# Will this change to a Trainium2 kernel pass its check?

The kernel runs 3 model parts in a row (pe, gru, lumina) on the 8 cores of one Trainium2 chip. It is written with Tile and Bass and kept as a source tree under src/, which a build step joins into one file. The check builds it, runs it in the instruction-level simulator with the race detector on, and compares the outputs with a reference. The source before the change passes.

## The change

~~~diff
--- a/src/common/rope.py
+++ b/src/common/rope.py
@@ -1,23 +1,23 @@
 from src.common.names import ALU, P
-def tables(k, jobs, wide, banks):
-    nc, sb = k.nc, k.sb
-    turned, copied = {}, {}
-    for g, (angles, out) in enumerate(jobs):
+class Tables:
+    def __init__(self, wide, banks):
+        self.wide, self.banks, self.turned, self.copied = wide, banks, {}, {}
+    def add(self, k, angles, out):
+        nc, sb, g = k.nc, k.sb, len(self.copied)
         n, slot = angles.shape[1], 4 * (g % 2)
-        k.pool.after(k.pe, turned.get(g - 2))
+        k.pool.after(k.pe, self.turned.get(g - 2))
         for h in range(2):
             src = angles.unsqueeze(3).broadcast_to([P, n, 32, 2])
-            spread = k.pool.mark(nc.gpsimd.tensor_copy(wide[:, slot : slot + n, h], src))
-        ps = sb.bank_bf(banks[g % 2])
+            spread = k.pool.mark(nc.gpsimd.tensor_copy(self.wide[:, slot : slot + n, h], src))
+        ps = sb.bank_bf(self.banks[g % 2])
         k.pe.after(k.pool, spread)
-        k.pe.after(k.act, copied.get(g - 2))
+        k.pe.after(k.act, self.copied.get(g - 2))
         for t in range(n):
-            src = wide[:, slot + t].rearrange("p h i two -> p (h i two)")
+            src = self.wide[:, slot + t].rearrange("p h i two -> p (h i two)")
             inst = nc.tensor.transpose(ps[:, t * P : (t + 1) * P], src, sb.k_ident[:, :])
-        turned[g] = k.pe.mark(inst)
-        k.act.after(k.pe, turned[g])
-        copied[g] = k.act.mark(nc.scalar.copy(out, ps[:, 0 : n * P].rearrange("p (t c b) -> p t c b", c=8, b=16)))
-    return copied[len(jobs) - 1]
+        self.turned[g] = k.pe.mark(inst)
+        k.act.after(k.pe, self.turned[g])
+        self.copied[g] = k.act.mark(nc.scalar.copy(out, ps[:, 0 : n * P].rearrange("p (t c b) -> p t c b", c=8, b=16)))
 class Turn:
     cos = sin = done = turned = None
 def rotate(k, raw, raw_mark, n, cos, sin, bank, bank_free, t1, t2, before, outs, adder):
--- /dev/null
+++ b/src/common/warm.py
@@ -0,0 +1,5 @@
+def warm(k, bank, count):
+    rhs = k.sb.k_mats[:, :, :].rearrange("p a b -> p (a b)")
+    for _ in range(count):
+        k.nc.tensor.matmul(k.sb.bank(bank), lhsT=k.sb.k_ident[:, :], rhs=rhs, start=True, stop=True)
+
--- a/src/lumina/enter.py
+++ b/src/lumina/enter.py
@@ -43,8 +43,10 @@
     for line, mark in free:
         k.pe.after(line, mark)
     batch.done(k.pool)
-    jobs = [(sb.l_angn[:, i], out[:, :].rearrange("p (c s b) -> p s c b", s=2, b=16)) for i, out in enumerate((sb.l_cosT, sb.l_sinT))]
-    return rope.tables(k, jobs, sb.l_angx, BANKS_ANGLES)
+    tables = rope.Tables(sb.l_angx, BANKS_ANGLES)
+    for i, out in enumerate((sb.l_cosT, sb.l_sinT)):
+        tables.add(k, sb.l_angn[:, i], out[:, :].rearrange("p (c s b) -> p s c b", s=2, b=16))
+    return tables.copied[1]
 def blank(k):
     nc, sb = k.nc, k.sb
     nc.vector.memset(sb.l_qa[64:128, :, :], 0.0)
--- a/src/pe/first.py
+++ b/src/pe/first.py
@@ -2,6 +2,7 @@
 from src.pe import norm, project
 from src.pe.config import CHUNKS, TILES, columns
 LAST = {3: 0, 7: 1, 9: 2}
+IDLE = {1: 3, 2: 3, 3: 3, 6: 2, 7: 3, 9: 2}
 def blank(k):
     nc, sb = k.nc, k.sb
     k.pool.chain(nc.gpsimd.memset(sb.pe_va[:, :, 64:192], 1.0))
@@ -11,15 +12,14 @@
     sb = k.sb
     n, p = norm.Norm(), project.Chunks()
     loads.consts.done(k.pe)
-    loads.angles.done(k.pool)
     jobs = [(sb.pe_angn[:, i, c[0] : c[0] + c[1]], columns(out, c)) for c in CHUNKS for i, out in enumerate((sb.pe_cosT, sb.pe_sinT))]
-    tables = rope.tables(k, jobs, sb.pe_angx, (4, 5))
+    tables = rope.Tables(sb.pe_angx, (4, 5))
     norm.stats(k, n, 0, loads.x[0])
     norm.rows(k, n, 0)
     norm.stats(k, n, 1, loads.x[1])
     norm.rows(k, n, 1)
     norm.scale(k, n, 0)
-    norm.turn(k, n, 0, (0, 1))
+    norm.turn(k, n, 0, (0, 1), project.BANK_SPARE, 10)
     marks = {}
     for t in range(2, TILES + 4):
         if t < TILES:
@@ -27,12 +27,15 @@
             norm.rows(k, n, t)
         if t - 1 < TILES:
             norm.scale(k, n, t - 1)
-            norm.turn(k, n, t - 1, (0, 1))
+            norm.turn(k, n, t - 1, (0, 1), project.BANK_SPARE, IDLE.get(t - 1, 0))
         if t == 3:
             scaled, bias = project.fold(k, loads.qkv, loads.early)
+            loads.angles.done(k.pool)
+        if 3 <= t < 9:
+            tables.add(k, *jobs[t - 3])
         i = LAST.get(t - 3)
         if i is not None:
-            project.turn(k, p, i, CHUNKS[i], tables, k.dve if i == 2 else k.pool)
+            project.turn(k, p, i, CHUNKS[i], tables.copied[2 * i + 1], k.dve if i == 2 else k.pool)
             project.values(k, p, i, CHUNKS[i], marks[i][2], bias)
         i = LAST.get(t - 1)
         if i is not None:
--- a/src/pe/layer.py
+++ b/src/pe/layer.py
@@ -12,24 +12,24 @@
         self.x = [Batch(tc, f"x{t}") for t in range(TILES)]
 def start(k):
     loads = Loads(k)
+    load.x_tiles(k, loads.x)
+    consts.load(k, loads.consts)
+    load.projection_weights(k, loads.qkv)
+    vectors.load_early(k, loads.early)
     load.angles(k, loads.angles)
-    consts.load(k, loads.consts)
-    load.x_tiles(k, loads.x)
-    vectors.load_early(k, loads.early)
-    load.projection_weights(k, loads.qkv)
     vectors.load_late(k, loads.late)
     return loads
 def run(k):
     nc, sb = k.nc, k.sb
     loads = start(k)
     loads.x[TILES - 1].done(k.sp)
-    for key, out, in_ in (*load.output_weights(k), *load.up_weights(k), *load.down_weights(k)[:5]):
+    for key, out, in_ in (*load.output_weights(k), *load.up_weights(k), *load.down_weights(k)[:4]):
         k.stream.push(key, out, in_)
     projected = first.run(k, loads)
     for which in range(2):
         k.sp.after(projected.turns[2, which].adder, projected.turns[2, which].done)
     load.own_rows(k, loads.own)
-    for key, out, in_ in load.down_weights(k)[5:]:
+    for key, out, in_ in load.down_weights(k)[4:]:
         k.stream.push(key, out, in_, [(k.dve, k.norms.rows[TILES - 1])])
     s = attention.run(k, projected)
     cols = vectors.turn(k, loads.late, 0, s.max_ring.read[s.max_ring.count - 2])
--- a/src/pe/load.py
+++ b/src/pe/load.py
@@ -6,7 +6,7 @@
         batches[t].load(k.nc.sync, k.sb.pe_x[:, t], k.ins["pe_x"][t * 128 : (t + 1) * 128, :])
 def angles(k, batch):
     for i, name in enumerate(("pe_cos", "pe_sin")):
-        batch.load(k.nc.gpsimd, k.sb.pe_angn[:, i], k.ins[name][:, :].rearrange("(t p) d -> p t d", p=128))
+        batch.load(k.nc.scalar, k.sb.pe_angn[:, i], k.ins[name][:, :].rearrange("(t p) d -> p t d", p=128))
 def own_rows(k, batch):
     nc, sb = k.nc, k.sb
     x = k.ins["pe_x"][:, :].rearrange("(i c b) d -> c i b d", c=8, b=16)
--- a/src/pe/norm.py
+++ b/src/pe/norm.py
@@ -1,4 +1,5 @@
 from src.common import consts
+from src.common.warm import warm
 from src.common.names import ALU, P
 from src.pe.config import CHUNKS, EPS, KC
 class Norm:
@@ -22,17 +23,18 @@
     nc, sb, slot = k.nc, k.sb, t % 3
     k.dve.after(k.pool, s.roots[t])
     k.dve.after(k.dve, s.stats[t])
-    k.dve.after(k.pe, s.turned.get(t - 2))
+    k.dve.after(k.pe, s.turned.get(t - 4))
     s.rows[t] = k.dve.mark(
-        nc.vector.tensor_scalar(out=sb.pe_hn[:, t % 2], in0=sb.pe_x[:, t], scalar1=sb.v_mv[:, slot, 0:1], scalar2=sb.v_rs[:, slot : slot + 1], op0=ALU.subtract, op1=ALU.mult)
+        nc.vector.tensor_scalar(out=sb.pe_hn[:, t % 4], in0=sb.pe_x[:, t], scalar1=sb.v_mv[:, slot, 0:1], scalar2=sb.v_rs[:, slot : slot + 1], op0=ALU.subtract, op1=ALU.mult)
     )
-def turn(k, s, t, banks):
+def turn(k, s, t, banks, spare, idle):
     nc, sb, bank = k.nc, k.sb, banks[t % 2]
     ps = sb.bank_bf(bank).rearrange("p (k t) -> p k t", k=KC)
+    warm(k, spare, idle)
     k.pe.after(k.dve, s.rows[t])
     k.pe.after(k.act, s.copied.get(t - 2))
     for c in range(KC):
-        inst = nc.tensor.transpose(ps[:, c], sb.pe_hn[:, t % 2, c:1024:KC], sb.k_ident[:, :])
+        inst = nc.tensor.transpose(ps[:, c], sb.pe_hn[:, t % 4, c:1024:KC], sb.k_ident[:, :])
     s.turned[t] = k.pe.mark(inst)
     first, blocks, at, n, _, _ = CHUNKS[min(t // 4, 2)]
     dst = sb.pe_hT[:, :, at : at + n].rearrange("p k (c i b) -> p k i c b", c=8, i=blocks)[:, :, t - first]
--- a/src/pe/plan.py
+++ b/src/pe/plan.py
@@ -1,7 +1,7 @@
 from src.common.names import BF, F32, P
 W_QKV, W_O, W_UP, W_DN, A0 = 4096, 10240, 26624, 92160, 157696
 X_TILES = W_DN + 45056
-DN_HEAD = 20
+DN_HEAD = 16
 ROWS = (
     ("w_qkv", W_QKV, (P, 3, 8, P), BF, "start", "qkv"),
     ("w_o", W_O, (P, 8, 1024), BF, "start", "wo"),
@@ -10,7 +10,7 @@
     ("w_dn_tail", W_DN + DN_HEAD * 2048, (P, 32 - DN_HEAD, 1024), BF, "att", "down"),
     ("pe_x", X_TILES, (P, 10, 1024), BF, "start", "qkv"),
     ("pe_hT", A0, (P, 8, 1280), BF, "start", "qkv"),
-    ("pe_hn", A0 + 20480, (P, 2, 1024), BF, "start", "qkv"),
+    ("pe_hn", W_DN + 32768, (P, 4, 1024), BF, "start", "qkv"),
     ("pe_qb", A0 + 24576, (P, 2, 512), BF, "start", "qkv"),
     ("pe_t1", A0 + 26624, (P, 2, 512), BF, "start", "qkv"),
     ("pe_t2", W_DN + 40960, (P, 2, 512), BF, "start", "qkv"),
--- a/src/pe/project.py
+++ b/src/pe/project.py
@@ -1,7 +1,7 @@
 from src.common import rope
 from src.common.names import ACT, ALU, P
 from src.pe.config import CHUNKS, KC
-BANK_Q, BANK_K, BANKS_TURN, BANKS_V = 2, 3, (4, 5), (6, 7)
+BANK_Q, BANK_K, BANKS_TURN, BANK_V, BANK_SPARE = 2, 3, (4, 5), 6, 7
 def fold(k, weights, early):
     nc, sb = k.nc, k.sb
     weights.done(k.pe)
@@ -41,8 +41,8 @@
         for c in range(KC):
             inst = nc.tensor.matmul(ps, lhsT=sb.w_qkv[:, which, c], rhs=sb.pe_hT[:, c, t0 : t0 + n], start=(c == 0), stop=(c == KC - 1))
         marks.append(k.pe.mark(inst))
-    ps = sb.bank(BANKS_V[i % 2])[:, 0:n]
-    k.pe.after(k.dve, s.values.get(i - 2))
+    ps = sb.bank(BANK_V)[:, 0:n]
+    k.pe.after(k.dve, s.values.get(i - 1))
     for t in range(n // P):
         for c in range(KC):
             at = t0 + t * P
@@ -74,7 +74,7 @@
 def values(k, s, i, chunk, mark, bias):
     nc, sb = k.nc, k.sb
     _, _, t0, n, _, _ = chunk
-    ps = sb.bank(BANKS_V[i % 2])[:, 0:n].rearrange("p (t f) -> p t f", f=P)
+    ps = sb.bank(BANK_V)[:, 0:n].rearrange("p (t f) -> p t f", f=P)
     a, tiles = t0 // P, n // P
     k.dve.after(k.pe, mark)
     k.dve.after(k.act, bias)
~~~

## Review

The diff moves pe_hn from A0 + 20480 to W_DN + 32768 with four slots and lowers DN_HEAD from 20 to 16 in src/pe/plan.py. Which rows of the plan lie on bytes W_DN + 32768 to W_DN + 40960, and for which phases do they live there?

~~~text
$ cat -n src/pe/plan.py | sed -n '1,70p'
1	from src.common.names import BF, F32, P
2	W_QKV, W_O, W_UP, W_DN, A0 = 4096, 10240, 26624, 92160, 157696
3	X_TILES = W_DN + 45056
4	DN_HEAD = 20
5	ROWS = (
6	    ("w_qkv", W_QKV, (P, 3, 8, P), BF, "start", "qkv"),
7	    ("w_o", W_O, (P, 8, 1024), BF, "start", "wo"),
8	    ("w_up", W_UP, (P, 8, 8, 512), BF, "start", "up"),
9	    ("w_dn", W_DN, (P, DN_HEAD, 1024), BF, "start", "down"),
10	    ("w_dn_tail", W_DN + DN_HEAD * 2048, (P, 32 - DN_HEAD, 1024), BF, "att", "down"),
11	    ("pe_x", X_TILES, (P, 10, 1024), BF, "start", "qkv"),
12	    ("pe_hT", A0, (P, 8, 1280), BF, "start", "qkv"),
13	    ("pe_hn", A0 + 20480, (P, 2, 1024), BF, "start", "qkv"),
14	    ("pe_qb", A0 + 24576, (P, 2, 512), BF, "start", "qkv"),
15	    ("pe_t1", A0 + 26624, (P, 2, 512), BF, "start", "qkv"),
16	    ("pe_t2", W_DN + 40960, (P, 2, 512), BF, "start", "qkv"),
17	    ("pe_cvb", A0 + 28672, (P, P), F32, "start", "qkv"),
18	    ("pe_qa", A0 + 29184, (P, 2, 1280), BF, "start", "att"),
19	    ("pe_ka", A0 + 34304, (P, 2, 1280), BF, "start", "att"),
20	    ("pe_va", A0 + 39424, (P, 10, 256), BF, "start", "att"),
21	    ("pe_cosT", A0 + 44544, (P, 1280), BF, "start", "qkv"),
22	    ("pe_sinT", A0 + 47104, (P, 1280), BF, "start", "qkv"),
23	    ("pe_mixall", A0 + 49664, (P, 8, 160), BF, "start", "wo"),
24	    ("v_bqkv", A0 + 53504, (1, 3, P), BF, "start", "qkv"),
25	    ("pe_angn", A0 + 52224, (P, 2, 10, 32), BF, "start", "qkv"),
26	    ("pe_angx", W_DN + 43008, (P, 8, 2, 32, 2), BF, "start", "qkv"),
27	    ("pe_PT0", A0, (P, 10, 512), BF, "att", "att"),
28	    ("pe_PT1", A0 + 10240, (P, 10, 512), BF, "att", "att"),
29	    ("pe_m2", A0 + 20480, (P, 2, 8, 2), F32, "att", "att"),
30	    ("pe_m1", A0 + 20608, (P, 2, 8), F32, "att", "att"),
31	    ("pe_ln", A0 + 20672, (P, 512), F32, "att", "att"),
32	    ("pe_rl", A0 + 22720, (P, 512), F32, "att", "att"),
33	    ("pe_mix", A0 + 24768, (P, 8, 160), BF, "att", "wo"),
34	    ("pe_xo", A0 + 44544, (P, 2, 1024), BF, "att", "att"),
35	    ("pe_xT", A0 + 52224, (P, 8, 160), BF, "att", "wo"),
36	    ("pe_x2", A0, (P, 8, 160), F32, "wo", "down"),
37	    ("pe_x2b", A0 + 5120, (P, 8, 160), BF, "wo", "wo"),
38	    ("pe_c", A0 + 7680, (P, 8, 160), F32, "wo", "wo"),
39	    ("pe_sq", A0 + 12800, (P, 8, 160), BF, "wo", "wo"),
40	    ("pe_h2", A0 + 15360, (P, 8, 160), BF, "wo", "up"),
41	    ("pe_rstd", A0 + 17920, (P, 2, 160), F32, "wo", "wo"),
42	    ("pe_hid", A0 + 29184, (P, 32, 160), BF, "up", "down"),
43	    ("pe_y0", A0 + 19200, (P, 8, 160), BF, "down", "gru_out"),
44	    ("pe_y0n", A0 + 21760, (P, 2, 1024), BF, "down", "gru"),
45	)
~~~

On those offsets pe_hn (4 x 1024 x 2 = 8192 bytes) fills W_DN + 32768 to 40960, between a 16-row w_dn and pe_t2, on bytes that w_dn_tail takes from "att" on, after pe_hn's last phase "qkv". Hazards: tail weights overwriting pe_hn, the fifth down weight's placement, warm matmuls in bank 7, one V bank, table counts, load order. What in src/pe/layer.py orders the tail pushes, and after which marks?

~~~text
$ cat -n src/pe/layer.py | sed -n '1,60p'
1	from src.common import consts, tables, vectors
2	from src.common.lines import Batch
3	from src.gru import layer as gru_layer
4	from src.lumina import layer as lumina_layer
5	from src.pe import attention, first, load, mlp, output
6	from src.pe.config import TILES
7	class Loads:
8	    def __init__(self, k):
9	        tc = k.tc
10	        self.early, self.late, self.consts, self.qkv = (Batch(tc, n) for n in ("early", "late", "consts", "qkv"))
11	        self.angles, self.own = Batch(tc, "angles"), Batch(tc, "own")
12	        self.x = [Batch(tc, f"x{t}") for t in range(TILES)]
13	def start(k):
14	    loads = Loads(k)
15	    load.angles(k, loads.angles)
16	    consts.load(k, loads.consts)
17	    load.x_tiles(k, loads.x)
18	    vectors.load_early(k, loads.early)
19	    load.projection_weights(k, loads.qkv)
20	    vectors.load_late(k, loads.late)
21	    return loads
22	def run(k):
23	    nc, sb = k.nc, k.sb
24	    loads = start(k)
25	    loads.x[TILES - 1].done(k.sp)
26	    for key, out, in_ in (*load.output_weights(k), *load.up_weights(k), *load.down_weights(k)[:5]):
27	        k.stream.push(key, out, in_)
28	    projected = first.run(k, loads)
29	    for which in range(2):
30	        k.sp.after(projected.turns[2, which].adder, projected.turns[2, which].done)
31	    load.own_rows(k, loads.own)
32	    for key, out, in_ in load.down_weights(k)[5:]:
33	        k.stream.push(key, out, in_, [(k.dve, k.norms.rows[TILES - 1])])
34	    s = attention.run(k, projected)
35	    cols = vectors.turn(k, loads.late, 0, s.max_ring.read[s.max_ring.count - 2])
36	    x_mark = output.own_transposed(k, loads.own, (2, 3), (s.max_ring.read[s.max_ring.count - 1],) * 2)
37	    h2 = output.run(k, x_mark, s)
38	    tables.use(k, tables.GELU)
39	    act, x2_mark = mlp.up(k, h2)
40	    tables.use(k, tables.GATES)
41	    for line in (k.act, k.dve):
42	        k.x.departed(line, k.x.sent)
43	    gru_layer.prefetch(k)
44	    lumina_layer.prefetch_early(k)
45	    entry = gru_layer.Entry(k, gru_layer.small_loads(k, [(k.pe, k.wo_done)]))
46	    return mlp.down(k, act, x2_mark, entry.chunk), entry
~~~

With the diff, pe_hn lies below pe_t2, and w_dn_tail would start at W_DN + 32768 with DN_HEAD 16. From the diff's hunk in src/pe/first.py: in which order do norm, tables, project.turn, project.values and the projection stand, and which tile index does each take?

~~~text
$ cat -n src/pe/first.py | sed -n '1,60p'
1	from src.common import rope
2	from src.pe import norm, project
3	from src.pe.config import CHUNKS, TILES, columns
4	LAST = {3: 0, 7: 1, 9: 2}
5	def blank(k):
6	    nc, sb = k.nc, k.sb
7	    k.pool.chain(nc.gpsimd.memset(sb.pe_va[:, :, 64:192], 1.0))
8	    k.pool.chain(nc.gpsimd.memset(sb.pe_qa[64:128, :, :], 0.0))
9	    return k.pool.chain(nc.gpsimd.memset(sb.pe_ka[64:128, :, :], 1.0))
10	def run(k, loads):
11	    sb = k.sb
12	    n, p = norm.Norm(), project.Chunks()
13	    loads.consts.done(k.pe)
14	    loads.angles.done(k.pool)
15	    jobs = [(sb.pe_angn[:, i, c[0] : c[0] + c[1]], columns(out, c)) for c in CHUNKS for i, out in enumerate((sb.pe_cosT, sb.pe_sinT))]
16	    tables = rope.tables(k, jobs, sb.pe_angx, (4, 5))
17	    norm.stats(k, n, 0, loads.x[0])
18	    norm.rows(k, n, 0)
19	    norm.stats(k, n, 1, loads.x[1])
20	    norm.rows(k, n, 1)
21	    norm.scale(k, n, 0)
22	    norm.turn(k, n, 0, (0, 1))
23	    marks = {}
24	    for t in range(2, TILES + 4):
25	        if t < TILES:
26	            norm.stats(k, n, t, loads.x[t])
27	            norm.rows(k, n, t)
28	        if t - 1 < TILES:
29	            norm.scale(k, n, t - 1)
30	            norm.turn(k, n, t - 1, (0, 1))
31	        if t == 3:
32	            scaled, bias = project.fold(k, loads.qkv, loads.early)
33	        i = LAST.get(t - 3)
34	        if i is not None:
35	            project.turn(k, p, i, CHUNKS[i], tables, k.dve if i == 2 else k.pool)
36	            project.values(k, p, i, CHUNKS[i], marks[i][2], bias)
37	        i = LAST.get(t - 1)
38	        if i is not None:
39	            marks[i] = project.products(k, p, i, CHUNKS[i], [(k.act, n.copied[t - 1]), (k.dve, scaled)])
40	            project.raw(k, p, i, CHUNKS[i][3], marks[i])
41	    k.norms, p.blank = n, blank(k)
42	    return p
~~~

The diff turns BANKS_V (6, 7) into one BANK_V 6 plus BANK_SPARE 7 and waits on values of i - 1 in src/pe/project.py. Which engine writes and reads the V bank there, and what waits stand in turn and values?

~~~text
$ cat -n src/pe/project.py | sed -n '1,80p'
1	from src.common import rope
2	from src.common.names import ACT, ALU, P
3	from src.pe.config import CHUNKS, KC
4	BANK_Q, BANK_K, BANKS_TURN, BANKS_V = 2, 3, (4, 5), (6, 7)
5	def fold(k, weights, early):
6	    nc, sb = k.nc, k.sb
7	    weights.done(k.pe)
8	    early.done(k.pe)
9	    ps, pv = sb.bank(BANK_Q), sb.bank(BANK_K)[:, 0:P]
10	    for i in range(2):
11	        for c in range(KC):
12	            nc.tensor.matmul(ps[:, i : i + 1], lhsT=sb.w_qkv[:, i, c], rhs=sb.v_ba[:, c : c + 1], start=(c == 0), stop=False)
13	        inst = nc.tensor.matmul(ps[:, i : i + 1], lhsT=sb.v_bqkv[:, i], rhs=sb.k_ones[0:1, 0:1], start=False, stop=True)
14	    qk = k.pe.mark(inst)
15	    for c in range(KC):
16	        nc.tensor.matmul(pv, lhsT=sb.v_ba[:, c : c + 1].broadcast_to([P, P]), rhs=sb.w_qkv[:, 2, c], start=(c == 0), stop=False)
17	    v = k.pe.mark(nc.tensor.matmul(pv, lhsT=sb.k_ones[0:1, :], rhs=sb.v_bqkv[:, 2], start=False, stop=True))
18	    early.done(k.dve)
19	    gains = k.dve.mark(nc.vector.tensor_copy(sb.v_gaf[:, :], sb.v_ga[:, :]))
20	    k.dve.after(k.pe, qk)
21	    nc.vector.tensor_copy(sb.v_cqk[:, :], ps[:, 0:2])
22	    k.act.after(k.pe, v)
23	    bias = k.act.mark(nc.scalar.copy(sb.pe_cvb[:, :], pv))
24	    k.dve.after(k.pe, v)
25	    k.dve.after(k.dve, gains)
26	    for c in range(KC):
27	        inst = nc.vector.tensor_scalar_mul(sb.w_qkv[:, :, c], sb.w_qkv[:, :, c], sb.v_gaf[:, c : c + 1])
28	    return k.dve.mark(inst), bias
29	class Chunks:
30	    def __init__(self):
31	        self.raw, self.turns, self.values = {}, {}, {}
32	def products(k, s, i, chunk, ready):
33	    nc, sb = k.nc, k.sb
34	    _, _, t0, n, _, _ = chunk
35	    for line, mark in ready:
36	        k.pe.after(line, mark)
37	    marks = []
38	    for which, bank in enumerate((BANK_Q, BANK_K)):
39	        ps = sb.bank(bank)[:, 0:n]
40	        k.pe.after(k.act, s.raw.get((i - 1, which)))
41	        for c in range(KC):
42	            inst = nc.tensor.matmul(ps, lhsT=sb.w_qkv[:, which, c], rhs=sb.pe_hT[:, c, t0 : t0 + n], start=(c == 0), stop=(c == KC - 1))
43	        marks.append(k.pe.mark(inst))
44	    ps = sb.bank(BANKS_V[i % 2])[:, 0:n]
45	    k.pe.after(k.dve, s.values.get(i - 2))
46	    for t in range(n // P):
47	        for c in range(KC):
48	            at = t0 + t * P
49	            inst = nc.tensor.matmul(ps[:, t * P : (t + 1) * P], lhsT=sb.pe_hT[:, c, at : at + P], rhs=sb.w_qkv[:, 2, c], start=(c == 0), stop=(c == KC - 1))
50	    marks.append(k.pe.mark(inst))
51	    return marks
52	def raw(k, s, i, n, marks):
53	    for which, bank in enumerate((BANK_Q, BANK_K)):
54	        k.act.after(k.pe, marks[which])
55	        before = s.turns.get((i - 1, which))
56	        if before:
57	            k.act.after(k.pool, before.cos)
58	        s.raw[i, which] = k.act.mark(
59	            k.nc.scalar.activation(out=k.sb.pe_qb[:, which, 0:n], in_=k.sb.bank(bank)[:, 0:n], func=ACT.Identity, bias=k.sb.v_cqk[:, which : which + 1], scale=1.0)
60	        )
61	def turn(k, s, i, chunk, tables, adder):
62	    sb = k.sb
63	    _, _, t0, n, _, _ = chunk
64	    cols = slice(t0, t0 + n)
65	    k.pool.after(k.act, tables)
66	    k.dve.after(k.act, tables)
67	    for which, dst in enumerate((sb.pe_qa, sb.pe_ka)):
68	        outs = [(slice(0, 64), dst[0:64, 0, cols]), (slice(64, 128), dst[0:64, 1, cols])]
69	        before = s.turns.get((i - 1, which))
70	        s.turns[i, which] = rope.rotate(
71	            k, sb.pe_qb[:, which, 0:n], (k.act, s.raw[i, which]), n, sb.pe_cosT[:, cols], sb.pe_sinT[:, cols], BANKS_TURN[which],
72	            (k.dve, before.sin if before else None), sb.pe_t1[:, which, 0:n], sb.pe_t2[:, which, 0:n], before, outs, adder,
73	        )
74	def values(k, s, i, chunk, mark, bias):
75	    nc, sb = k.nc, k.sb
76	    _, _, t0, n, _, _ = chunk
77	    ps = sb.bank(BANKS_V[i % 2])[:, 0:n].rearrange("p (t f) -> p t f", f=P)
78	    a, tiles = t0 // P, n // P
79	    k.dve.after(k.pe, mark)
80	    k.dve.after(k.act, bias)
~~~

The three files show project.turn passing BANKS_TURN (4, 5), the banks of the tables, to rope.rotate with a bank_free mark of None for i = 0; raw(0) stands at t = 4, table jobs 2 and 3 at t = 5 and 6, turn(0) at t = 6. In rotate, what does PE wait for before it writes banks 4 and 5, and who reads them?

~~~text
$ cat -n src/common/rope.py | sed -n '1,60p'
1	from src.common.names import ALU, P
2	def tables(k, jobs, wide, banks):
3	    nc, sb = k.nc, k.sb
4	    turned, copied = {}, {}
5	    for g, (angles, out) in enumerate(jobs):
6	        n, slot = angles.shape[1], 4 * (g % 2)
7	        k.pool.after(k.pe, turned.get(g - 2))
8	        for h in range(2):
9	            src = angles.unsqueeze(3).broadcast_to([P, n, 32, 2])
10	            spread = k.pool.mark(nc.gpsimd.tensor_copy(wide[:, slot : slot + n, h], src))
11	        ps = sb.bank_bf(banks[g % 2])
12	        k.pe.after(k.pool, spread)
13	        k.pe.after(k.act, copied.get(g - 2))
14	        for t in range(n):
15	            src = wide[:, slot + t].rearrange("p h i two -> p (h i two)")
16	            inst = nc.tensor.transpose(ps[:, t * P : (t + 1) * P], src, sb.k_ident[:, :])
17	        turned[g] = k.pe.mark(inst)
18	        k.act.after(k.pe, turned[g])
19	        copied[g] = k.act.mark(nc.scalar.copy(out, ps[:, 0 : n * P].rearrange("p (t c b) -> p t c b", c=8, b=16)))
20	    return copied[len(jobs) - 1]
21	class Turn:
22	    cos = sin = done = turned = None
23	def rotate(k, raw, raw_mark, n, cos, sin, bank, bank_free, t1, t2, before, outs, adder):
24	    nc, sb, r = k.nc, k.sb, Turn()
25	    r.adder = adder
26	    ps = sb.bank(bank)[:, 0:n]
27	    for line in (k.pe, k.pool):
28	        line.after(*raw_mark)
29	    k.pe.after(*bank_free)
30	    r.turned = k.pe.mark(nc.tensor.matmul(ps, lhsT=sb.k_turn[:, :], rhs=raw, start=True, stop=True))
31	    if before:
32	        k.pool.after(before.adder, before.done)
33	        k.dve.after(before.adder, before.done)
34	    r.cos = k.pool.mark(nc.gpsimd.tensor_mul(t1, raw, cos))
35	    k.dve.after(k.pe, r.turned)
36	    r.sin = k.dve.mark(nc.vector.tensor_mul(t2, ps, sin))
37	    adder.after(k.pool, r.cos)
38	    adder.after(k.dve, r.sin)
39	    for rows, dst in outs:
40	        inst = adder.e.tensor_tensor(out=dst, in0=t1[rows], in1=t2[rows], op=ALU.add)
41	        r.done = k.pool.chain(inst) if adder is k.pool else k.dve.mark(inst)
42	    return r
~~~

The src/pe/first.py loop puts norm.turn(t - 1) ahead of the new table job at each t. In src/pe/norm.py, which ACT, DVE and Pool marks does each part wait for, and could one of them make PE wait for an ACT instruction as late as the copy of table job 2 or 3?

~~~text
$ cat -n src/pe/norm.py | sed -n '1,50p'
1	from src.common import consts
2	from src.common.names import ALU, P
3	from src.pe.config import CHUNKS, EPS, KC
4	class Norm:
5	    def __init__(self):
6	        self.stats, self.roots, self.rows, self.turned, self.copied = {}, {}, {}, {}, {}
7	def stats(k, s, t, x_batch):
8	    nc, sb, slot = k.nc, k.sb, t % 3
9	    x = sb.pe_x[:, t]
10	    x_batch.done(k.dve)
11	    nc.vector.bn_stats(sb.v_st[:, slot, 0], x[:, 0:512])
12	    m = k.dve.mark(nc.vector.bn_stats(sb.v_st[:, slot, 1], x[:, 512:1024]))
13	    k.dve.after(k.dve, m)
14	    s.stats[t] = k.dve.mark(nc.vector.bn_aggr(sb.v_mv[:, slot], sb.v_st[:, slot].rearrange("p a b -> p (a b)")))
15	def rows(k, s, t):
16	    nc, sb, slot = k.nc, k.sb, t % 3
17	    rs = sb.v_rs[:, slot : slot + 1]
18	    k.pool.after(k.dve, s.stats[t])
19	    k.pool.chain(nc.gpsimd.tensor_scalar_add(rs, sb.v_mv[:, slot, 1:2], EPS))
20	    s.roots[t] = k.pool.mark(consts.inverse_root(k, rs, 1))
21	def scale(k, s, t):
22	    nc, sb, slot = k.nc, k.sb, t % 3
23	    k.dve.after(k.pool, s.roots[t])
24	    k.dve.after(k.dve, s.stats[t])
25	    k.dve.after(k.pe, s.turned.get(t - 2))
26	    s.rows[t] = k.dve.mark(
27	        nc.vector.tensor_scalar(out=sb.pe_hn[:, t % 2], in0=sb.pe_x[:, t], scalar1=sb.v_mv[:, slot, 0:1], scalar2=sb.v_rs[:, slot : slot + 1], op0=ALU.subtract, op1=ALU.mult)
28	    )
29	def turn(k, s, t, banks):
30	    nc, sb, bank = k.nc, k.sb, banks[t % 2]
31	    ps = sb.bank_bf(bank).rearrange("p (k t) -> p k t", k=KC)
32	    k.pe.after(k.dve, s.rows[t])
33	    k.pe.after(k.act, s.copied.get(t - 2))
34	    for c in range(KC):
35	        inst = nc.tensor.transpose(ps[:, c], sb.pe_hn[:, t % 2, c:1024:KC], sb.k_ident[:, :])
36	    s.turned[t] = k.pe.mark(inst)
37	    first, blocks, at, n, _, _ = CHUNKS[min(t // 4, 2)]
38	    dst = sb.pe_hT[:, :, at : at + n].rearrange("p k (c i b) -> p k i c b", c=8, i=blocks)[:, :, t - first]
39	    k.act.after(k.pe, s.turned[t])
40	    s.copied[t] = k.act.mark(nc.scalar.copy(dst, ps.rearrange("p k (c b) -> p k c b", b=16)))
~~~

The layer hunk pushes the tail weights on k.stream with marks and the norm files use mark, after and chain. Where are these methods and the stream's push defined, so that the semantics of a mark and the queue of the pushes can be read?

~~~text
$ grep -rnE 'def (mark|after|chain|push|done|load|departed|bank|bank_bf|down_weights|up_weights|pump)\(|^class |k\.stream|\.norms\b' src
src/main.py:11:class Kern:
src/pe/first.py:41:    k.norms, p.blank = n, blank(k)
src/pe/norm.py:4:class Norm:
src/pe/output.py:29:        k.stream.wait(k.pe, f"w_o{i}")
src/pe/layer.py:7:class Loads:
src/pe/layer.py:27:        k.stream.push(key, out, in_)
src/pe/layer.py:33:        k.stream.push(key, out, in_, [(k.dve, k.norms.rows[TILES - 1])])
src/pe/mlp.py:15:            k.stream.wait(k.pe, f"w_up{j // 4}")
src/pe/mlp.py:37:                    k.stream.wait(k.pe, f"w_dn{j // 4}")
src/pe/project.py:29:class Chunks:
src/pe/attention.py:6:class State:
src/pe/load.py:22:def up_weights(k):
src/pe/load.py:25:def down_weights(k):
src/gru/output.py:11:        k.stream.wait(k.pe, f"g_w_o{i}")
src/gru/layer.py:9:            k.stream.push(key, out, in_, [(k.pe, mark)])
src/gru/layer.py:16:class Entry:
src/gru/steps.py:6:class Steps:
src/gru/steps.py:76:        k.stream.wait(k.pe, f"g_w_in{i}")
src/gru/steps.py:82:        k.stream.wait(k.pe, f"g_w_back{i}")
src/common/arena.py:16:class Arena:
src/common/arena.py:31:    def bank(self, first, count=1):
src/common/arena.py:33:    def bank_bf(self, first, count=1):
src/common/lines.py:1:class Line:
src/common/lines.py:7:    def mark(self, inst):
src/common/lines.py:11:    def chain(self, inst):
src/common/lines.py:15:    def after(self, line, value):
src/common/lines.py:19:class Batch:
src/common/lines.py:22:    def load(self, engine, out, in_):
src/common/lines.py:26:    def done(self, line):
src/common/stream.py:2:class Stream:
src/common/stream.py:8:    def push(self, key, out, in_, free=()):
src/common/results.py:2:class Rows:
src/common/consts.py:19:def load(k, batch):
src/common/rope.py:21:class Turn:
src/common/exchange.py:1:class Exchange:
src/common/exchange.py:23:    def departed(self, line, sent):
src/common/softmax.py:2:class Pass:
src/build.py:43:class Module:
src/build.py:158:def load(name):
src/lumina/output.py:12:        k.stream.wait(k.pe, f"l_w_o{i}")
(48 lines in all)
~~~

The grep put mark, chain, after and Batch in src/common/lines.py. In rotate, PE waits for raw_mark and bank_free, the latter None for i = 0, and norm.turn(5) waits for copied[3] of t = 4: none of these waits names copied[2] or copied[3] of the tables. Does after wait for just the given count, or for more?

~~~text
$ cat -n src/common/lines.py | sed -n '1,45p'
1	class Line:
2	    def __init__(self, tc, engine, name):
3	        self.e, self.name = engine, name
4	        self.sem = tc.alloc_semaphore(f"line_{name}")
5	        self.n = 0
6	        self.seen = {}
7	    def mark(self, inst):
8	        inst.then_inc(self.sem, 1)
9	        self.n += 1
10	        return self.n
11	    def chain(self, inst):
12	        value = self.mark(inst)
13	        self.after(self, value)
14	        return value
15	    def after(self, line, value):
16	        if value and self.seen.get(line.name, 0) < value:
17	            self.e.wait_ge(line.sem, value)
18	            self.seen[line.name] = value
19	class Batch:
20	    def __init__(self, tc, name):
21	        self.name, self.sem, self.n = name, tc.alloc_semaphore(f"batch_{name}"), 0
22	    def load(self, engine, out, in_):
23	        engine.dma_start(out=out, in_=in_).then_inc(self.sem, 16)
24	        self.n += 16
25	        return self
26	    def done(self, line):
27	        if line.seen.get(self.name, 0) < self.n:
28	            line.e.wait_ge(self.sem, self.n)
29	            line.seen[self.name] = self.n
~~~

The grep showed bank and bank_bf in src/common/arena.py lines 31 and 33. Do bank(4) and bank_bf(4) give the same PSUM bytes, and how do the phases of the plan rows place SBUF tiles?

~~~text
$ cat -n src/common/arena.py | sed -n '1,60p'
1	from src.common.names import BF, F32, P
2	FIRST, END = 16512, 229344
3	BANK = 512
4	STAGES = ("start", "qkv", "att", "wo", "up", "down", "gru", "gru_out", "l_in", "l_qkv", "l_att", "l_wo", "l_ff", "l_down", "end")
5	WIDTH = {BF: 2, F32: 4}
6	def row_bytes(shape, dtype):
7	    n = WIDTH[dtype]
8	    for d in shape[1:]:
9	        n *= d
10	    return n
11	def clash(a, b):
12	    (_, at_a, shape_a, type_a, from_a, to_a), (_, at_b, shape_b, type_b, from_b, to_b) = a, b
13	    bytes_meet = at_a < at_b + row_bytes(shape_b, type_b) and at_b < at_a + row_bytes(shape_a, type_a)
14	    stage = STAGES.index
15	    return bytes_meet and stage(from_a) <= stage(to_b) and stage(from_b) <= stage(to_a)
16	class Arena:
17	    def __init__(self, nc, rows):
18	        self.rows = list(rows)
19	        for i, a in enumerate(self.rows):
20	            assert a[1] % 32 == 0 and FIRST + a[1] + row_bytes(a[2], a[3]) <= END, a
21	            for b in self.rows[:i]:
22	                assert not clash(a, b), (a, b)
23	        self._whole = {}
24	        for name, at, shape, dtype, _, _ in self.rows:
25	            self._whole[name] = nc.alloc_sbuf_tensor_at(name, list(shape), dtype, offset=FIRST + at)
26	            setattr(self, name, self._whole[name])
27	        self._psum = nc.alloc_psum_tensor("psum_banks", [P, 8 * BANK], F32)
28	    def whole(self, names):
29	        shapes = {name: shape for name, _, shape, _, _, _ in self.rows}
30	        return [*(self._whole[n][tuple(slice(None) for _ in shapes[n])] for n in names), self._psum[:, :]]
31	    def bank(self, first, count=1):
32	        return self._psum[:, first * BANK : (first + count) * BANK]
33	    def bank_bf(self, first, count=1):
34	        return self.bank(first, count).bitcast(BF)
~~~

The layer file waits on k.sp for the turns of chunk 2 before the tail pushes, and the grep put push in src/common/stream.py line 8. On which engine's queue does push start the load, and which semaphore does it wait for, so that the tail may not overwrite pe_hn?

~~~text
$ cat -n src/common/stream.py | sed -n '1,40p'
1	LANES = 6
2	class Stream:
3	    def __init__(self, tc, sp):
4	        self.sp = sp
5	        self.sems = [tc.alloc_semaphore(f"stream_{i}") for i in range(LANES)]
6	        self.count = 0
7	        self.at = {}
8	    def push(self, key, out, in_, free=()):
9	        i, lane = self.count, self.count % LANES
10	        if i >= LANES:
11	            self.sp.e.wait_ge(self.sems[lane], 16 * (i // LANES))
12	        for line, mark in free:
13	            self.sp.after(line, mark)
14	        self.sp.e.dma_start(out=out, in_=in_).then_inc(self.sems[lane], 16)
15	        self.at[key] = i
16	        self.count += 1
17	    def wait(self, line, key):
18	        i = self.at[key]
19	        lane, value = i % LANES, 16 * (i // LANES + 1)
20	        name = f"stream_{lane}"
21	        if line.seen.get(name, 0) < value:
22	            line.e.wait_ge(self.sems[lane], value)
23	            line.seen[name] = value
~~~

The diff's slice changes from [:5] to [:4] and the angle loads move to nc.scalar; the grep put down_weights at src/pe/load.py line 25. How many rows does each down weight fill, does the fifth lie in w_dn_tail for a DN_HEAD of 16, and which queues carry the loads?

~~~text
$ cat -n src/pe/load.py | sed -n '1,45p'
1	from concourse import bass
2	from src.pe.config import TILES
3	from src.pe.plan import DN_HEAD
4	def x_tiles(k, batches):
5	    for t in range(TILES):
6	        batches[t].load(k.nc.sync, k.sb.pe_x[:, t], k.ins["pe_x"][t * 128 : (t + 1) * 128, :])
7	def angles(k, batch):
8	    for i, name in enumerate(("pe_cos", "pe_sin")):
9	        batch.load(k.nc.gpsimd, k.sb.pe_angn[:, i], k.ins[name][:, :].rearrange("(t p) d -> p t d", p=128))
10	def own_rows(k, batch):
11	    nc, sb = k.nc, k.sb
12	    x = k.ins["pe_x"][:, :].rearrange("(i c b) d -> c i b d", c=8, b=16)
13	    mine = x[bass.ds(k.pid, 1)]
14	    batch.load(nc.sync, sb.pe_xo[:, 0], mine[0:1, 0:8].squeeze(0))
15	    batch.load(nc.sync, sb.pe_xo[0:32, 1], mine[0:1, 8:10].squeeze(0))
16	def projection_weights(k, batch):
17	    for i, name in enumerate(("pe_w_q", "pe_w_k", "pe_w_v")):
18	        batch.load(k.nc.scalar, k.sb.w_qkv[:, i], k.ins[name][:, :].rearrange("(p k) n -> p k n", k=8))
19	def output_weights(k):
20	    src = k.ins["pe_w_o"][:, :].rearrange("(k p) n -> p k n", p=128)
21	    return [(f"w_o{i}", k.sb.w_o[:, 4 * i : 4 * i + 4], src[:, 4 * i : 4 * i + 4]) for i in range(2)]
22	def up_weights(k):
23	    src = k.ins["pe_w_up"][:, :].rearrange("(k p) (g n) -> p g k n", p=128, n=512)
24	    return [(f"w_up{g}", k.sb.w_up[:, g], src[:, g]) for g in range(8)]
25	def down_weights(k):
26	    src = k.ins["pe_w_down"][:, :].rearrange("(j p) n -> p j n", p=128)
27	    head = DN_HEAD // 4
28	    out = [(f"w_dn{g}", k.sb.w_dn[:, 4 * g : 4 * g + 4], src[:, 4 * g : 4 * g + 4]) for g in range(head)]
29	    for g in range(head, 8):
30	        at = 4 * g - DN_HEAD
31	        out.append((f"w_dn{g}", k.sb.w_dn_tail[:, at : at + 4], src[:, 4 * g : 4 * g + 4]))
32	    return out
~~~

The warm helper of the diff multiplies k_ident by all of k_mats into bank 7 after loads.consts.done on PE, and the grep put the constants' load in src/common/consts.py line 19. Are k_mats and k_ident wholly loaded by that batch, and does inverse_root touch PE or ACT?

~~~text
$ cat -n src/common/consts.py | sed -n '1,50p'
1	import numpy as np
2	import ml_dtypes
3	from src.common.names import ALU, BF, F32, P
4	ROWS = (
5	    ("k_mats", 0, (P, 4, P), BF, "start", "end"),
6	    ("k_minus", 1024, (P, P), F32, "start", "end"),
7	    ("k_neghalf", 3200, (P, 1), F32, "start", "end"),
8	    ("k_eps", 3232, (P, 4), F32, "start", "end"),
9	)
10	EPS_COLS = (1e-5, 1e-6, 0.0, 1.0)
11	def tables():
12	    ident, turn, head = np.eye(P), np.zeros((P, P)), np.zeros((P, P))
13	    for i in range(0, P, 2):
14	        turn[i + 1, i], turn[i, i + 1] = -1.0, 1.0
15	    head[:64, :64] = head[64:, 64:] = 1.0 / 64
16	    return np.concatenate([ident, turn, head, np.ones((P, P))], axis=1).astype(ml_dtypes.bfloat16)
17	def name_matrices(sb):
18	    sb.k_ident, sb.k_turn, sb.k_head, sb.k_ones = (sb.k_mats[:, i] for i in range(4))
19	def load(k, batch):
20	    nc, sb = k.nc, k.sb
21	    packed = nc.inline_tensor(tables(), name="const_tables")
22	    minus = nc.inline_tensor((-np.eye(P)).astype(np.float32), name="const_minus")
23	    batch.load(nc.scalar, sb.k_mats[:, :, :].rearrange("p a b -> p (a b)"), packed[:, :])
24	    batch.load(nc.scalar, sb.k_minus[:, :], minus[:, :])
25	    nc.gpsimd.memset(sb.k_neghalf[:, :], -0.5)
26	    for i, eps in enumerate(EPS_COLS):
27	        inst = nc.gpsimd.memset(sb.k_eps[:, i : i + 1], eps)
28	    k.pool.chain(inst)
29	def inverse_root(k, x, n, rows=P):
30	    return k.nc.gpsimd.tensor_tensor(out=x, in0=x, in1=k.sb.k_neghalf[0:rows, :].broadcast_to([rows, n]), op=ALU.pow)
~~~

k_mats is wholly loaded by the consts batch, which closes the warm operand. ACT marks by loop order: copied[0..2] 1 to 3, fold bias 4, job 0 5, copied[3] 6, job 1 7, raw(0) 8 and 9, copied[4] 10, job 2 11, copied[5] 12, job 3 13. PE needs 11 and 13 before rotate(0), yet waits for 8 and 9. Does the check report that race?

## Verdict

1. The change spreads the six table jobs over t = 3 to 8, moves pe_hn, uses one V bank and adds warm matmuls in bank 7.
2. pe_hn ends at W_DN + 32768 + 8192 = W_DN + 40960, where pe_t2 starts. w_dn is now 16 x 2048 = 32768 bytes; load.py 27-31 puts w_dn4 in the tail. Stream.push uses sp, which waits for chunk 2's turns (layer.py 29-30), later than the transposes. Closed.
3. V bank: values(i - 1) is issued before products(i), at t = 6 and 8, then at t = 10 in that order, so the wait has a mark. Closed.
4. Warm: consts.py 23 loads all of k_mats, and PE waits for that batch. Other users of bank 7 were not read; open, weighed low.
5. Banks 4 and 5 carry both the tables and rotate. Before, the copies of all six jobs preceded raw(0) on ACT, so rotate's wait for raw (rope.py 27-28) covered them.
6. Now raw(0) is ACT mark 8 and 9 at t = 4; the copies of jobs 2 and 3 are marks 11 and 13. At t = 6 rotate(0) on PE waits for 8 and 9, with bank_free None. norm.turn(5) waits for mark 6; rows[5] and the Pool spread bring no later ACT mark. The matmuls overwrite banks 4 and 5 while ACT may still read them. This likely fires.
7. Jobs 4 and 5 follow rotate(0)'s Pool adder, which waits for DVE's read; their spreads hold PE. Closed.

Forecast: data race.

## The check

~~~text
tile_stack_pe_gru_lumina.py: 44 modules, 1643 lines
E   concourse.bass_interp.WorkerRaceCondition: Worker process crashed during simulation: 1 (exit code 1), 2 (exit code 1), 3 (exit code 1), 4 (exit code 1), 5 (exit code 1), 6 (exit code 1), 7 (exit code 1), 8 (exit code 1)
E   Worker 1 raised bass_rust.PsumBankConflict: PSUM bank conflict (core 0): Activation READ(psum_banks) and the earlier PE WRITE(psum_banks) both use PSUM bank 4, partitions 0-31, and nothing orders them: the earlier instruction is PE instruction #159 and engine Activation is only synchronized with PE instructions through #146. Two engines may not access one 2048-byte PSUM bank within the same 32-partition quadrant at the same time, reads included and whether or not their bytes overlap (here partitions 0-127 on PE and 0-127 on Activation): the bank is one single-ported RAM per partition and the hardware does not arbitrate. On trn2 the NEFF runs to completion and NRT reports TRAINIUM_NC_ERROR_TYPE_PSUM_COLLISION (NRT_EXEC_COMPLETED_WITH_ERR, code 1004), a colliding read can return corrupted data and a colliding Activation or DVE write is mostly dropped; measured for every pairing of a PE write, an Activation read or write and a DVE read or write in one block, clean across quadrants and across banks. Order the two with a semaphore wait, or put them on different banks. (neuron-cc's sch
E   Prior Instruction I-594 :  PE Matmult wait:S[line_act]>=8 out=[dt.float32@psum_banks_set+2048:[[4096, 128], [1, 512]]] in=[dt.bfloat16@timed_kernel/pe_qb_124_set:[[1024, 128], [1, 512]], dt.bfloat16@timed_kernel/k_mats_101_set+128:[[512, 128], [1, 128]]] start_tensor_calc=True stop_tensor_calc=True tile_size=(128, 128) tile_position=(0, 0)  update:S[line_pe]++1 layer=timed_kernel
E   Current Instruction I-556 : ACT TensorCopy wait:S[line_pe]>=13 out=[dt.bfloat16@timed_kernel/pe_cosT_131_set+512:[[1280, 128], [16, 4], [64, 8], [1, 16]]] in=[dt.bfloat16@psum_banks_set+4096:[[8192, 128], [1, 512]]]  update:S[line_act]++1 layer=timed_kernel
E   Prior WRITE AP: PhysicalAccessPattern(ap=[[4096, 128], [1, 512]], offset=2048, dtype=dt.float32, dynamic_ap_info=None, memref='psum_banks', memsetref='psum_banks_set', shape_register=None, bass_ap=None)
E   Current READ AP: PhysicalAccessPattern(ap=[[8192, 128], [1, 512]], offset=4096, dtype=dt.bfloat16, dynamic_ap_info=None, memref='psum_banks', memsetref='psum_banks_set', shape_register=None, bass_ap=None)
E   Prior Instruction Traceback:
E     File "test_sim_stack_pe_gru_lumina.py", line 1161, in test_tile_stack_pe_gru_lumina
E       _rtest()
E     File "test_sim_stack_pe_gru_lumina.py", line 867, in test_tile_stack_pe_gru_lumina
E       _ret = tile_stack_pe_gru_lumina_kernel(tc, ins, outs)
E     File "src/main.py:35, in tile_stack_pe_gru_lumina_kernel
E       schedule__run(k)
E     File "src/schedule.py:12, in schedule__run
E       y, entry = pe_layer__run(k)
E     File "src/pe/layer.py:28, in pe_layer__run
E       projected = pe_first__run(k, loads)
E     File "src/pe/first.py:38, in pe_first__run
E       pe_project__turn(k, p, i, pe_config__CHUNKS[i], tables.copied[2 * i + 1], k.dve if i == 2 else k.pool)
E     File "src/pe/project.py:70, in pe_project__turn
E       s.turns[i, which] = common_rope__rotate(
E     File "src/common/rope.py:30, in common_rope__rotate
E       r.turned = k.pe.mark(nc.tensor.matmul(ps, lhsT=sb.k_turn[:, :], rhs=raw, start=True, stop=True))
E   Current Instruction Traceback:
E     File "test_sim_stack_pe_gru_lumina.py", line 1161, in test_tile_stack_pe_gru_lumina
E       _rtest()
E     File "test_sim_stack_pe_gru_lumina.py", line 867, in test_tile_stack_pe_gru_lumina
E       _ret = tile_stack_pe_gru_lumina_kernel(tc, ins, outs)
E     File "src/main.py:35, in tile_stack_pe_gru_lumina_kernel
E       schedule__run(k)
E     File "src/schedule.py:12, in schedule__run
E       y, entry = pe_layer__run(k)
E     File "src/pe/layer.py:28, in pe_layer__run
E       projected = pe_first__run(k, loads)
E     File "src/pe/first.py:35, in pe_first__run
E       tables.add(k, *jobs[t - 3])
E     File "src/common/rope.py:20, in add
E       self.copied[g] = k.act.mark(nc.scalar.copy(out, ps[:, 0 : n * common_names__P].rearrange("p (t c b) -> p t c b", c=8, b=16)))
E   (The other workers' errors are in this exception's `raised`, and on stderr.)
1 failed
~~~

## Finding the cause

Yes, the check reported the predicted pair: PE matmul of rotate, waiting for line_act at 8, against the ACT copy into pe_cosT at offset 512, both in PSUM bank 4. That is job 2 against rotate(0). Does a PE wait for the newest table copy, placed before project.turn in src/pe/first.py, clear the conflict in banks 4 and 5?

PsumBankConflict on bank 4: the PE matmul of rope.rotate (rope.py line 30) waits for line_act at 8, and nothing orders it with the bank's read by the ACT copy of Tables.add (rope.py line 20). The diff's line tables.add(k, *jobs[t - 3]) issues jobs 2 and 3 at t = 5 and 6, after raw(0) at t = 4. raw(0) takes ACT marks 8 and 9, while the copies of jobs 2 and 3 take 11 and 13. rotate(0) at t = 6 gets bank_free None and waits for raw alone, so PE may overwrite banks 4 and 5 before those copies end. Before the change, the copies of all six jobs preceded raw(0) on ACT, so the same wait covered them.

~~~diff
--- a/src/pe/first.py
+++ b/src/pe/first.py
@@ -35,6 +35,7 @@
             tables.add(k, *jobs[t - 3])
         i = LAST.get(t - 3)
         if i is not None:
+            k.pe.after(k.act, tables.copied[len(tables.copied) - 1])
             project.turn(k, p, i, CHUNKS[i], tables.copied[2 * i + 1], k.dve if i == 2 else k.pool)
             project.values(k, p, i, CHUNKS[i], marks[i][2], bias)
         i = LAST.get(t - 1)
~~~

The check likely passes. At t = 6 PE waits for ACT mark 13, which needs PE's already issued transposes of job 3 and no later PE work, so no cycle arises. Other users of bank 7 were not read and remain the open risk.

~~~text
tile_stack_pe_gru_lumina.py: 44 modules, 1644 lines
Relative error of output 0 in the simulator: 2.944e-03
Relative error of output 1 in the simulator: 3.911e-03
Relative error of output 2 in the simulator: 4.379e-03
1 passed
~~~

## Why

In src/pe/first.py the change issues table jobs 2 and 3 at t = 5 and 6, after raw(0) at t = 4. At t = 6 rotate(0) in src/common/rope.py makes PE wait for line_act at 8 before its matmul writes bank 4, while job 2's ACT copy out of that bank takes mark 11. The check raised PsumBankConflict on that matmul and that copy, with nothing ordering them. With a PE wait for the newest table copy, mark 13, before project.turn, the check passed. That wait also covers job 3 in bank 5, a pair the runs do not isolate.

In these versions, rotate(0) held where PE's wait on ACT covered the copies of all table jobs already issued, and failed where it left out those of jobs 2 and 3.

Read before the verdict: src/pe/plan.py:1-70, src/pe/layer.py:1-60, src/pe/first.py:1-60, src/pe/project.py:1-80, src/common/rope.py:1-60, src/pe/norm.py:1-50, src/common/lines.py:1-45, src/common/arena.py:1-60, src/common/stream.py:1-40, src/pe/load.py:1-45, src/common/consts.py:1-50.
